# Will this change to a Trainium2 kernel pass its check?

The kernel runs 3 model parts in a row (fnetl, yuan, dsdec) on the 8 cores of one Trainium2 chip. It is written with Tile and Bass and kept as a source tree under src/, which a build step joins into one file. The check builds it, runs it in the instruction-level simulator with the race detector on, and compares the outputs with a reference. The source before the change passes.

## The change

~~~diff
--- a/src/common/constants.py
+++ b/src/common/constants.py
@@ -1,5 +1,5 @@
 import numpy as np
-from concourse import mybir
+from concourse import bass, mybir
 from src.common.stream import Load
 COPY = mybir.ActivationFunctionType.Copy
 IDENT, TURN_Y, TURN_D, CAUSAL, BLOCKS = 0, 128, 256, 384, 512
@@ -24,6 +24,11 @@
     for b in range(3):
         t[32 * b : 32 * b + 32, BLOCKS + b] = 1.0
     return t
+def own_mask(kit, row):
+    last = np.zeros((8 * 128, 1), np.float32)
+    last[7 * 128 :] = 1.0
+    table = kit.nc.inline_tensor(last, name="last_core")
+    return Load("MASK", kit.arena["MASK"], kit.arena["MASK"][:], table[bass.ds(row, 128), :])
 def vec(kit, name, first=0, count=None):
     at, blocks = VECTORS[name]
     return kit.arena["VECB"][:, at + first : at + first + (blocks if count is None else count)]
--- a/src/common/evacuate.py
+++ b/src/common/evacuate.py
@@ -1,5 +1,5 @@
 from src.common import fold
-def by_receiver(kit, s, blocks, banks, product, *, per_part, tokens):
+def by_receiver(kit, s, blocks, banks, product, *, per_part, tokens, after_part=None):
     nc, a, pe = kit.nc, kit.arena, kit.pe
     left = []
     for m in range(blocks):
@@ -17,4 +17,6 @@
         if m % per_part == per_part - 1:
             s.ends(kit.act, a[f"OUT{m // per_part}"])
             s.ends(kit.dve, a[f"OUT{m // per_part}"])
+            if after_part:
+                after_part(m // per_part)
 
--- a/src/common/exchange.py
+++ b/src/common/exchange.py
@@ -1,34 +1,41 @@
+from typing import NamedTuple
 from concourse import mybir
 from concourse.libnrt import PhysicalAddress, get_dma_mask_from_physical, logical_to_physical_core_id
 CORES = [list(range(8))]
 ARMS = 128
+class Part(NamedTuple):
+    src: object
+    dst: object
+    form: dict
+    slot: object = None
+def gather(src, dst):
+    return Part(src, dst, dict(repeat="R p f -> S p R f"))
+def scatter(src, dst):
+    return Part(src, dst, dict(rearrange="R p S f -> S p R f"))
+def to_root(src, dst, slot):
+    return Part(src, dst, {}, slot)
 class Exchange:
     def __init__(self, tc):
         self.tc = tc
-    def _send(self, parts, root=None, **form):
-        outs = [dst for _, dst in parts] + ([root[1]] if root else [])
+    def send(self, *parts):
+        outs = [part.dst for part in parts]
         with self.tc.collective(replica_groups=CORES, shared_outs=outs, sems=len(outs)) as cc:
-            steps = [
-                cc.remote_dma_broadcast_einops(dst, src, remote_sem=arrived, **form) for (src, dst), arrived in zip(parts, cc.sems)
-            ]
-            if root:
-                self._to_root(cc, cc.sems[len(parts)], *root)
-            for (_, dst), arrived, step in zip(parts, cc.sems, steps):
-                cc.wait_inc(arrived, step, acquire=[dst])
+            waits = []
+            for part, arrived in zip(parts, cc.sems):
+                if part.slot:
+                    self._to_root(cc, arrived, part)
+                else:
+                    waits.append((part, arrived, cc.remote_dma_broadcast_einops(part.dst, part.src, remote_sem=arrived, **part.form)))
+            for part, arrived, step in waits:
+                cc.wait_inc(arrived, step, acquire=[part.dst])
         self.tc.no_sync_barrier()
-    def gather(self, *parts, root=None, pattern="R p f -> S p R f"):
-        self._send(parts, root, repeat=pattern)
-    def scatter(self, *parts, root=None, pattern="R p S f -> S p R f"):
-        self._send(parts, root, rearrange=pattern)
-    def to_root(self, *root):
-        self._send((), root)
-    def _to_root(self, cc, arrived, src, dst, slot):
+    def _to_root(self, cc, arrived, part):
         for arm in self.tc.SwitchCoreId([mybir.EngineType.Pool], n=ARMS):
             rank, root = place_of(arm)
             engines = get_dma_mask_from_physical(int(arm), root.phys)
-            cc.remote_dma(slot(rank), src, remote_sem=arrived, pid=root.pnc, routing_id=root.rid, dma_engine_mask=engines)
+            cc.remote_dma(part.slot(rank), part.src, remote_sem=arrived, pid=root.pnc, routing_id=root.rid, dma_engine_mask=engines)
             if rank == 0:
-                cc.wait_inc(arrived, sum(masks_to_root(arm)), acquire=[dst])
+                cc.wait_inc(arrived, sum(masks_to_root(arm)), acquire=[part.dst])
     def on_root(self, engines):
         for arm in self.tc.SwitchCoreId(engines, n=ARMS):
             if place_of(arm)[0] == 0:
--- a/src/common/plan.py
+++ b/src/common/plan.py
@@ -7,20 +7,18 @@
     "C": 24576,
     "D": 16384,
     "F": 27648,
-    "H": 14336,
+    "H": 12288,
     "OUT": 10240,
     "IN": 10240,
     "W1": 2560,
-    "W2": 2560,
-    "W3": 1280,
-    "W4": 1280,
+    "W2": 6144,
     "W6": 4864,
     "W7": 1280,
     "W8": 1280,
     "W9": 1664,
     "W11": 4096,
     "W12": 768,
-    "W13": 3328,
+    "W13": 2304,
 }
 PLACES = {
     "CB": ("K", 0, (128, 640), bf),
@@ -38,6 +36,7 @@
     "LNR": ("K", 4320, (128, 160), f32),
     "GCR": ("K", 4960, (3, 512), bf),
     "QP": ("K", 5984, (128, 5, 3, 32), bf),
+    "MASK": ("K", 7488, (128, 1), f32),
     "ZERO": ("K", 6976, (128, 256), bf),
     "X": ("A", 0, (128, 5, 1024), bf),
     "CD": ("A", 10240, (128, 8, 1024), bf),
@@ -57,9 +56,9 @@
     "FOLD": ("H", 0, (128, 4, 256), bf),
     "VS": ("W1", 0, (128, 8, 80), f32),
     "CV": ("W2", 0, (128, 8, 80), f32),
-    "SQ": ("W3", 0, (128, 8, 80), bf),
-    "X1B0": ("W4", 0, (128, 4, 80), bf),
-    "X1B1": ("W4", 640, (128, 4, 80), bf),
+    "SQ": ("W2", 2560, (128, 8, 80), bf),
+    "X1B0": ("W2", 3840, (128, 4, 80), bf),
+    "X1B1": ("W2", 4480, (128, 4, 80), bf),
     "VB": ("W7", 0, (128, 8, 80), bf),
     "Y0T": ("W8", 0, (128, 8, 80), bf),
     "Y0G": ("F", 0, (80, 8, 1024), bf),
@@ -85,14 +84,15 @@
     "MIX": ("D", 14336, (128, 2, 320), bf),
     "X2": ("W1", 0, (128, 16, 40), f32),
     "HT": ("W2", 0, (128, 16, 40), f32),
-    "SQ2": ("W3", 0, (128, 16, 40), bf),
-    "H2T0": ("W4", 0, (128, 8, 40), bf),
-    "H2T1": ("W4", 640, (128, 8, 40), bf),
+    "SQ2": ("W2", 2560, (128, 16, 40), bf),
+    "H2T0": ("W2", 3840, (128, 8, 40), bf),
+    "H2T1": ("W2", 4480, (128, 8, 40), bf),
     "HID": ("W6", 0, (128, 6, 320), bf),
     "SG": ("W9", 0, (128, 2, 320), bf),
     "Y1T": ("W8", 0, (128, 16, 40), bf),
     "Y1R": ("W11", 0, (128, 2048), bf),
-    "Y1X": ("W12", 0, (128, 16, 24), bf),
+    "XM": ("W11", 0, (128, 16, 24), bf),
+    "P24": ("W7", 0, (128, 2, 8, 24), bf),
     "WG3": ("A", 0, (128, 16, 684), bf),
     "WU3": ("A", 21888, (128, 16, 684), bf),
     "LATT": ("B", 0, (128, 4, 3, 1024), bf),
@@ -103,22 +103,25 @@
     "ROT": ("F", 24576, (128, 3, 8, 64), bf),
     "WUK": ("H", 0, (128, 4, 256), bf),
     "WUV": ("H", 2048, (128, 4, 256), bf),
-    "WUKT": ("H", 4096, (128, 2, 512), bf),
-    "WO3": ("H", 6144, (128, 2, 2048), bf),
-    "GX": ("IN", 0, (128, 8, 384), bf),
+    "WUKT": ("B", 30720, (128, 2, 512), bf),
+    "WO3": ("H", 4096, (128, 2, 2048), bf),
+    "GX0": ("W2", 0, (128, 8, 192), bf),
+    "GX1": ("W2", 3072, (128, 8, 192), bf),
+    "X3T": ("W12", 0, (128, 16, 24), bf),
     "GO": ("OUT", 0, (128, 8, 384), bf),
     "X4": ("W1", 0, (128, 16, 24), f32),
     "HT3": ("W2", 0, (128, 16, 24), f32),
     "DR": ("W2", 0, (128, 576), f32),
-    "SQ3": ("W3", 0, (128, 16, 24), bf),
-    "H3T": ("W4", 0, (128, 16, 24), bf),
+    "SQ3": ("W2", 2560, (128, 16, 24), bf),
+    "H3T": ("W2", 3840, (128, 16, 24), bf),
     "PR": ("W6", 0, (128, 1040), bf),
     "PRT": ("W6", 2080, (128, 9, 96), bf),
     "CTX": ("W6", 3808, (128, 512), bf),
     "OS": ("W7", 0, (128, 16, 24), bf),
     "Y2T": ("W8", 0, (128, 16, 24), bf),
     "SG3": ("W9", 0, (128, 6, 24), f32),
-    "FS": ("W9", 576, (128, 16, 24), bf),
+    "FS0": ("W9", 576, (128, 8, 24), bf),
+    "FS1": ("W9", 960, (128, 8, 24), bf),
     "HID3": ("W9", 1344, (128, 6, 24), bf),
     "Y2R": ("W11", 0, (128, 2048), bf),
     "QS": ("W13", 0, (128, 8, 36), bf),
@@ -129,6 +132,6 @@
     "MX3": ("W13", 2112, (128, 2, 24), bf),
     "LNT": ("W13", 2208, (128, 5, 3), bf),
     "PD": ("W13", 2240, (128, 3), bf),
-    "LNB": ("W13", 2272, (128, 512), bf),
+    "LNB": ("D", 14592, (128, 512), bf),
 }
 
--- a/src/dsdec/config.py
+++ b/src/dsdec/config.py
@@ -7,7 +7,6 @@
 HID = 5472 // 8
 FT = [(128 * m, min(128, HID - 128 * m)) for m in range(6)]
 SCALE = 0.072168784
-LAST = 7
 ROW = 36
 ALL = ("core_a", "core_b", "hbm")
 SPEC = {
--- /dev/null
+++ b/src/dsdec/stage_enter.py
@@ -0,0 +1,21 @@
+from src.dsdec.config import KD
+def run(kit):
+    nc, a, pe, act, dve = kit.nc, kit.arena, kit.pe, kit.act, kit.dve
+    with kit.section("dsdec_enter") as s:
+        half = KD // 2
+        for part in range(2):
+            total = a.bank(part, 192)
+            for r in range(8):
+                ins = nc.tensor.matmul(total, a["CB"][:, :128], a[f"GX{part}"][:, r, :], start=r == 0, stop=r == 7)
+            line, engine = (act, nc.scalar) if part else (dve, nc.vector)
+            copy = nc.scalar.copy if part else nc.vector.tensor_copy
+            pe.hold(engine, pe.tick(ins))
+            s.ends(pe, a[f"GX{part}"])
+            x = a["X3T"][:, half * part : half * part + half, :]
+            line.tick(copy(x, total.rearrange("p (m t) -> p m t", m=half)))
+            s.ends(line, a["X3T"])
+        kit.stream.feed(20, after=(pe, pe.n))
+        s.last()
+        s.ends(pe, a["CB"])
+        s.ends_all(pe, act, dve)
+
--- a/src/dsdec/stage_ffn.py
+++ b/src/dsdec/stage_ffn.py
@@ -1,15 +1,14 @@
 from concourse import mybir
 from src.common.layout import cols, zero_tail
 from src.dsdec import small_norm
-from src.dsdec.config import B, FT, KD, LAST
+from src.dsdec.config import B, FT, KD
 ACTF, MULT = mybir.ActivationFunctionType, mybir.AluOpType.mult
 def run(kit):
     nc, a, pe, act, dve = kit.nc, kit.arena, kit.pe, kit.act, kit.dve
     with kit.section("dsdec_ffn") as s:
         ident, total = a["CB"][:, :128], a.bank(0, KD * B)
-        pe.tick(nc.tensor.matmul(total, ident, a["GX"][:, LAST, :], start=True, stop=False))
-        s.ends(pe, a["GX"])
-        kit.warm(s, 4, 4)
+        nc.tensor.matmul(total, ident, a["X3T"][:], start=True, stop=False)
+        kit.warm(s, 5, 4)
         dve.tick(zero_tail(nc.vector, a["HID3"]))
         for r in range(8):
             ins = nc.tensor.matmul(total, ident, a["GO"][:, r, :], start=False, stop=r == 7)
@@ -36,16 +35,21 @@
             gated = act.tick(nc.scalar.activation(a["SG3"][rows, m, :], gate[rows, m, :], ACTF.Silu))
             act.hold(nc.vector, gated)
             made = dve.tick(nc.vector.tensor_tensor(a["HID3"][rows, m, :], a["SG3"][rows, m, :], up[rows, m, :], MULT))
+        s.ends(pe, a["H3T"])
         dve.hold(nc.tensor, made)
-        out = a.bank(3, KD * B).rearrange("p (m t) -> p m t", m=KD)
-        for m in range(KD):
-            for k in range(len(FT)):
-                ins = nc.tensor.matmul(out[:, m, :], a["WDN"][:, k, cols(m)], a["HID3"][:, k, :], start=k == 0, stop=k == len(FT) - 1)
-        pe.hold(nc.scalar, pe.tick(ins))
-        act.tick(nc.scalar.copy(a["FS"][:], out))
-        s.ends(act, a["FS"])
+        for part in range(2):
+            out = a.bank(3 + part, KD // 2 * B).rearrange("p (m t) -> p m t", m=KD // 2)
+            for m in range(KD // 2):
+                for k in range(len(FT)):
+                    w = a["WDN"][:, k, cols(KD // 2 * part + m)]
+                    ins = nc.tensor.matmul(out[:, m, :], w, a["HID3"][:, k, :], start=k == 0, stop=k == len(FT) - 1)
+            line, engine = (act, nc.scalar) if part else (dve, nc.vector)
+            copy = nc.scalar.copy if part else nc.vector.tensor_copy
+            pe.hold(engine, pe.tick(ins))
+            line.tick(copy(a[f"FS{part}"][:], out))
+            s.ends(line, a[f"FS{part}"])
         s.last()
-        s.ends(pe, *a.get("GO", "CB", "SQ3", "ONES_B", "H3T", "WG3", "WU3", "HID3", "WDN"))
+        s.ends(pe, *a.get("X3T", "GO", "CB", "SQ3", "ONES_B", "WG3", "WU3", "HID3", "WDN"))
         s.ends(act, *a.get("SQ3", "LNR", "EPS", "SG3"))
         s.ends(dve, *a.get("X4", "HT3", "H3T", "LNR", "VECB", "SG3", "HID3"))
         s.ends_all(pe, act, dve)
--- a/src/dsdec/stage_finish.py
+++ b/src/dsdec/stage_finish.py
@@ -4,15 +4,16 @@
 def run(kit):
     nc, a, pe, act, dve = kit.nc, kit.arena, kit.pe, kit.act, kit.dve
     with kit.section("dsdec_finish") as s:
-        total = a.bank(0, KD * B)
         kit.warm(s, 4, 4)
-        for r in range(8):
-            ins = nc.tensor.matmul(total, a["CB"][:, :128], a["GX"][:, r, :], start=r == 0, stop=r == 7)
-        pe.hold(nc.vector, pe.tick(ins))
-        n = dve.tick(nc.vector.tensor_tensor(a["Y2T"][:], total.rearrange("p (m t) -> p m t", m=KD), a["X4"][:], ADD))
+        for part in range(2):
+            total, m = a.bank(part, 192), slice(KD // 2 * part, KD // 2 * part + KD // 2)
+            for r in range(8):
+                ins = nc.tensor.matmul(total, a["CB"][:, :128], a[f"IN{part}"][:, r, 0:192], start=r == 0, stop=r == 7)
+            pe.hold(nc.vector, pe.tick(ins))
+            n = dve.tick(nc.vector.tensor_tensor(a["Y2T"][:, m, :], total.rearrange("p (m t) -> p m t", m=KD // 2), a["X4"][:, m, :], ADD))
         dve.hold(nc.tensor, n)
         for half in range(2):
-            rows = a.bank(1 + half, 1024, rows=B, dtype=BF)
+            rows = a.bank(2 + half, 1024, rows=B, dtype=BF)
             for j in range(8):
                 ins = nc.tensor.transpose(rows[:, 128 * j : 128 * j + 128], a["Y2T"][:, 8 * half + j, :], a["CB"][:, :128])
             line, engine = (dve, nc.vector) if half else (act, nc.scalar)
@@ -22,7 +23,7 @@
         s.ends(act, a["Y2R"])
         s.ends(dve, a["Y2R"])
         s.last()
-        s.ends(pe, *a.get("GX", "CB", "Y2T"))
+        s.ends(pe, *a.get("IN0", "IN1", "CB", "Y2T"))
         s.ends(dve, *a.get("X4", "Y2T"))
         s.ends_all(pe, act, dve)
 
--- a/src/dsdec/stage_queries.py
+++ b/src/dsdec/stage_queries.py
@@ -1,6 +1,6 @@
 from concourse import mybir
 from src.dsdec import small_norm
-from src.dsdec.config import B, DOWN, KC, KD, LAST, SCALE
+from src.dsdec.config import B, DOWN, KC, KD, SCALE
 ACTF = mybir.ActivationFunctionType
 def contract(kit, out, weights, first, count, moving):
     for k in range(KD):
@@ -11,14 +11,13 @@
 def run(kit):
     nc, a, pe, act, dve = kit.nc, kit.arena, kit.pe, kit.act, kit.dve
     with kit.section("dsdec_queries") as s:
-        x3, h = a["GX"][:, LAST, :].rearrange("p (m t) -> p m t", m=KD), a["H3T"]
+        x3, h = a["X3T"][:], a["H3T"]
         squared = act.tick(nc.scalar.activation(a["SQ3"][:], x3, ACTF.Square))
         dve.hold(nc.tensor, small_norm.run(kit, x3, "dsdec_g_a", a.bank(7, B), squared=squared))
         heads = a.bank(0, 4 * B).rearrange("p (j t) -> p j t", j=4)
         for j, (first, count) in enumerate(((0, 128), (192, 128), (128, 64), (320, 64))):
             ins = contract(kit, heads[:count, j, :], a["WQ3"], first, count, h)
         pe.hold(nc.scalar, pe.tick(ins))
-        kit.stream.feed(20, after=(pe, 1))
         nc.scalar.copy(a["QB"][:, 0:2, :], heads[:, 0:2, :])
         raw = act.tick(nc.scalar.copy(a["QB"][:64, 2:4, :], heads[:64, 2:4, :]))
         down = a.bank(1, B, rows=DOWN)
@@ -44,7 +43,7 @@
         s.ends(dve, a["QS"])
         s.last()
         s.ends(pe, *a.get("SQ3", "ONES_B", "H3T", "WQ3", "WKV", "WUKT", "QB", "M3"))
-        s.ends(act, *a.get("GX", "SQ3", "LNR", "EPS", "QB"))
-        s.ends(dve, *a.get("GX", "HT3", "H3T", "LNR", "VECB"))
+        s.ends(act, *a.get("X3T", "SQ3", "LNR", "EPS", "QB"))
+        s.ends(dve, *a.get("X3T", "HT3", "H3T", "LNR", "VECB"))
         s.ends_all(pe, act, dve)
 
--- a/src/fnetl/stage_rows.py
+++ b/src/fnetl/stage_rows.py
@@ -5,11 +5,12 @@
 from src.fnetl import dft
 from src.fnetl.config import ROWS
 MULT = mybir.AluOpType.mult
-def run(kit, row):
+def run(kit, rank):
     nc, a, pe, act, dve = kit.nc, kit.arena, kit.pe, kit.act, kit.dve
     with kit.section("fnetl_rows") as s:
-        own = kit.ins["fnetl_x"][bass.ds(row, ROWS), :]
-        constants.start_tables(kit, nc.scalar, [Load("XO", a["XO"], a["XO"][:ROWS, :], own)])
+        own = kit.ins["fnetl_x"][bass.ds(rank * ROWS, ROWS), :]
+        mask = constants.own_mask(kit, rank * 128)
+        constants.start_tables(kit, nc.scalar, [Load("XO", a["XO"], a["XO"][:ROWS, :], own), mask])
         kit.stream.feed(until="WK")
         nc.scalar.preload_act_table_set(norm.TABLES)
         identity = constants.cast_tables(kit)
--- a/src/schedule.py
+++ b/src/schedule.py
@@ -1,8 +1,9 @@
 from concourse import mybir
+from src.common.exchange import gather, scatter, to_root
 from src.common.kit import Kit
 from src.dsdec import config as dsdec_config
 from src.dsdec import loads as dsdec_loads
-from src.dsdec import stage_attend, stage_cache, stage_out, stage_queries
+from src.dsdec import stage_attend, stage_cache, stage_enter, stage_out, stage_queries
 from src.dsdec import stage_ffn as dsdec_ffn
 from src.dsdec import stage_finish as dsdec_finish
 from src.fnetl import config as fnetl_config
@@ -25,23 +26,21 @@
     dsdec(kit)
     assert not kit.stream.pending, kit.stream.pending[0].key
 def gather_halves(kit, name):
-    kit.exchange.gather(*((flat(kit.arena[f"{name}{part}"]), kit.arena[f"IN{part}"][:]) for part in range(2)))
+    kit.exchange.send(*(gather(flat(kit.arena[f"{name}{part}"]), kit.arena[f"IN{part}"][:]) for part in range(2)))
 def scatter_parts(kit):
-    kit.exchange.scatter(*((kit.arena[f"OUT{part}"][:], kit.arena[f"IN{part}"][:]) for part in range(2)))
+    kit.exchange.send(*(scatter(kit.arena[f"OUT{part}"][:], kit.arena[f"IN{part}"][:]) for part in range(2)))
 def store(kit, out, rows):
     for _ in kit.exchange.on_root([mybir.EngineType.SP]):
         kit.nc.sync.dma_start(out, rows, max_dma_last_dim=2048)
 def fnetl(kit):
-    row = kit.nc.scalar.partition_id() * fnetl_config.ROWS
-    stage_rows.run(kit, row)
+    stage_rows.run(kit, kit.nc.scalar.partition_id())
     gather_halves(kit, "X1B")
     stage_ffn.run(kit)
     scatter_parts(kit)
     stage_norm.run(kit)
 def yuan(kit):
-    a = kit.arena
-    rows = (a["Y0R"][:80, :], a["Y0G"][:], lambda r: a["Y0G"][:, r, :])
-    kit.exchange.gather((flat(a["ZN"]), a["GZ"][:]), root=rows)
+    a, send = kit.arena, kit.exchange.send
+    send(gather(flat(a["ZN"]), a["GZ"][:]), to_root(a["Y0R"][:80, :], a["Y0G"][:], lambda r: a["Y0G"][:, r, :]))
     prepare.turn_angles(kit, 0)
     stage_attention.run(kit)
     store(kit, kit.outs[0][:, :].rearrange("(r p) f -> p r f", r=8), a["Y0G"][:])
@@ -49,25 +48,26 @@
     yuan_norm.run(kit)
     gather_halves(kit, "H2T")
     yuan_ffn.run(kit)
-    scatter_parts(kit)
+    last_rows = [gather(a["P24"][:, part].rearrange("p m t -> p (m t)"), a[f"GX{part}"][:]) for part in range(2)]
+    rows = [scatter(a[f"OUT{part}"][:], a[f"IN{part}"][:]) for part in range(2)]
+    send(last_rows[0], rows[0], last_rows[1], rows[1])
+def dsdec(kit):
+    nc, a, send = kit.nc, kit.arena, kit.exchange.send
     stage_cache.prepare_weights(kit)
-    stage_finish.run(kit)
-def dsdec(kit):
-    nc, a, exchange = kit.nc, kit.arena, kit.exchange
-    exchange.gather((flat(a["Y1X"]), a["GX"][:]))
+    stage_enter.run(kit)
+    stage_queries.run(kit)
+    send(scatter(a["QS"][:], a["GQ"][:]))
     stage_cache.turn_sequence(kit, 1)
-    stage_queries.run(kit)
-    y1 = nc.dram_tensor("y1_rows", [320, 2048], mybir.dt.bfloat16)
-    rows = (a["Y1R"][:40, :], y1[:, :], lambda r: y1[40 * r : 40 * r + 40, :])
-    exchange.scatter((a["QS"][:], a["GQ"][:]), root=rows)
     stage_cache.turn_sequence(kit, 2)
     stage_attend.run(kit)
-    exchange.scatter((a["CS"][:], a["GC"][:]))
+    send(scatter(a["CS"][:], a["GC"][:]))
+    stage_finish.run(kit)
     stage_out.run(kit)
-    exchange.gather((flat(a["OS"]), a["GO"][:]))
+    y1 = nc.dram_tensor("y1_rows", [320, 2048], mybir.dt.bfloat16)
+    send(gather(flat(a["OS"]), a["GO"][:]), to_root(a["Y1R"][:40, :], y1[:, :], lambda r: y1[40 * r : 40 * r + 40, :]))
     dsdec_ffn.run(kit)
     store(kit, kit.outs[1][:, :], y1[:, :])
-    exchange.to_root(flat(a["FS"]), a["GX"][:], lambda r: a["GX"][:, r, :])
+    send(*(to_root(flat(a[f"FS{part}"]), a[f"IN{part}"][:], lambda r, part=part: a[f"IN{part}"][:, r, 0:192]) for part in range(2)))
     dsdec_finish.run(kit)
     nc.sync.dma_start(kit.outs[2][:, :], a["Y2R"][:24, :])
 
--- a/src/yuan/config.py
+++ b/src/yuan/config.py
@@ -6,6 +6,7 @@
 HID = F // 8
 FT = [(128 * m, min(128, HID - 128 * m)) for m in range(6)]
 TT = [(0, 120), (120, 120), (240, 80)]
+LATE = 16
 SCALE = 0.088388348
 ALL = ("core_a", "core_b", "hbm")
 SPEC = {
--- a/src/yuan/stage_ffn.py
+++ b/src/yuan/stage_ffn.py
@@ -1,7 +1,7 @@
 from concourse import mybir
 from src.common import evacuate, norm
 from src.common.layout import cols, zero_tail
-from src.yuan.config import FT, KD, ROWS, T
+from src.yuan.config import FT, KD, LATE, ROWS, T
 SILU, MULT = mybir.ActivationFunctionType.Silu, mybir.AluOpType.mult
 BANKS = ((0, 1), (2, 3), (4, 5), (6, 7))
 def run(kit):
@@ -45,14 +45,20 @@
             for k in range(len(FT)):
                 if m == 0:
                     dve.hold(nc.tensor, made[k])
-                ins = nc.tensor.matmul(out, a["WDN"][:, k, cols(m)], a["HID"][:, k, :], start=k == 0, stop=k == len(FT) - 1)
-            return ins
+                nc.tensor.matmul(out, a["WDN"][:, k, cols(m)], a["HID"][:, k, :], start=k == 0, stop=False)
+            return nc.tensor.matmul(out[:, T - 24 :], a["CB"][:, :128], a["XM"][:, m, :], start=False, stop=True)
+        def last_rows(part):
+            act.hold(nc.vector)
+            dve.chain()
+            late = a[f"OUT{part}"][:, 7, :].rearrange("p (m t) -> p m t", m=8)[:, :, LATE:]
+            dve.tick(nc.vector.tensor_copy(a["P24"][:, part], late))
+            s.ends(dve, a["P24"])
         dve.hold(nc.tensor, made[2])
         kit.stream.hold(nc.tensor, "WDN")
-        evacuate.by_receiver(kit, s, KD, (4, 5, 6, 7, 0, 1, 2, 3), product, per_part=8, tokens=ROWS)
+        evacuate.by_receiver(kit, s, KD, (4, 5, 6, 7, 0, 1, 2, 3), product, per_part=8, tokens=ROWS, after_part=last_rows)
         s.last()
         s.ends(pool, a["HID"])
-        s.ends(pe, *a.get("HID", "WDN"))
+        s.ends(pe, *a.get("HID", "WDN", "XM", "CB"))
         s.ends(act, a["SG"])
         s.ends(dve, *a.get("SG", "HID"))
         s.ends_all(pe, act, dve)
--- a/src/yuan/stage_finish.py
+++ b/src/yuan/stage_finish.py
@@ -12,12 +12,7 @@
             line, engine = (act, nc.scalar) if part else (dve, nc.vector)
             copy = nc.scalar.copy if part else nc.vector.tensor_copy
             pe.hold(engine, full)
-            if part == 0:
-                kit.stream.feed(9, after=(pe, full))
             n = line.tick(copy(a["Y1T"][:, m, :], a.bank(part, 320).rearrange("p (m t) -> p m t", m=KZ)))
-            line.chain()
-            line.tick(copy(a["Y1X"][:, m, :], a["Y1T"][:, m, 16:40]))
-            s.ends(line, a["Y1X"])
             line.hold(nc.tensor, n)
             rows = a.bank(2 + part, 1024, rows=ROWS, dtype=mybir.dt.bfloat16)
             for j in range(KZ):
--- a/src/yuan/stage_norm.py
+++ b/src/yuan/stage_norm.py
@@ -1,7 +1,7 @@
 from concourse import mybir
 from src.common import fold, norm
 from src.common.constants import vec
-from src.yuan.config import D, KZ, ROWS
+from src.yuan.config import D, KZ, LATE, ROWS
 from src.yuan.enter import z_rows
 ACTF, ALU = mybir.ActivationFunctionType, mybir.AluOpType
 def run(kit):
@@ -33,9 +33,13 @@
             m, out = slice(KZ * part, KZ * part + KZ), a[f"H2T{part}"]
             dve.tick(nc.vector.tensor_tensor(out[:], a["HT"][:, m, :], norm.over(rate, KZ), ALU.mult))
             s.ends(dve, out)
+        late = a["X2"][:, :, LATE:]
+        dve.tick(nc.vector.tensor_scalar_mul(a["XM"][:], late, a["MASK"][:]))
+        dve.chain()
+        dve.tick(nc.vector.tensor_tensor(late, late, a["XM"][:], ALU.subtract))
         s.last()
         s.ends(pe, *a.get("Y0T", "SQ2", "ONES_B", "CB"))
         s.ends(act, *a.get("SQ2", "LNR", "EPS"))
-        s.ends(dve, *a.get("X2", "HT", "LNR", "VECB"))
+        s.ends(dve, *a.get("XM", "MASK", "X2", "HT", "LNR", "VECB"))
         s.ends_all(pe, act, dve)
 
~~~

## Review

The diff splits the output of dsdec/stage_ffn.py into banks 3 and 4, moves the warm bank from 4 to 5, and drops the tick on the first matmul. From that hunk: which banks, waits and engine counts stand between the first matmul on bank 0 and the copy into FS?

~~~text
$ cat -n src/dsdec/stage_ffn.py | sed -n '1,55p'
1	from concourse import mybir
2	from src.common.layout import cols, zero_tail
3	from src.dsdec import small_norm
4	from src.dsdec.config import B, FT, KD, LAST
5	ACTF, MULT = mybir.ActivationFunctionType, mybir.AluOpType.mult
6	def run(kit):
7	    nc, a, pe, act, dve = kit.nc, kit.arena, kit.pe, kit.act, kit.dve
8	    with kit.section("dsdec_ffn") as s:
9	        ident, total = a["CB"][:, :128], a.bank(0, KD * B)
10	        pe.tick(nc.tensor.matmul(total, ident, a["GX"][:, LAST, :], start=True, stop=False))
11	        s.ends(pe, a["GX"])
12	        kit.warm(s, 4, 4)
13	        dve.tick(zero_tail(nc.vector, a["HID3"]))
14	        for r in range(8):
15	            ins = nc.tensor.matmul(total, ident, a["GO"][:, r, :], start=False, stop=r == 7)
16	        x4 = total.rearrange("p (m t) -> p m t", m=KD)
17	        pe.hold(nc.scalar, pe.tick(ins))
18	        squared = act.tick(nc.scalar.activation(a["SQ3"][:], x4, ACTF.Square))
19	        act.hold(nc.vector, squared)
20	        dve.tick(nc.vector.tensor_copy(a["X4"][:], x4))
21	        dve.chain()
22	        dve.hold(nc.tensor, small_norm.run(kit, a["X4"][:], "dsdec_g_m", a.bank(7, B), squared=squared))
23	        nc.scalar.preload_act_table(ACTF.Silu)
24	        pe.hold(nc.sync)
25	        gate, up = (a.bank(bank, len(FT) * B).rearrange("p (m t) -> p m t", m=len(FT)) for bank in (1, 2))
26	        for out, name in ((gate, "WG3"), (up, "WU3")):
27	            for m, (first, count) in enumerate(FT):
28	                for k in range(KD):
29	                    ins = nc.tensor.matmul(out[:count, m, :], a[name][:, k, first : first + count], a["H3T"][:, k, :], start=k == 0, stop=k == KD - 1)
30	            if name == "WG3":
31	                pe.hold(nc.scalar, pe.tick(ins))
32	        pe.hold(nc.vector, pe.tick(ins))
33	        dve.chain()
34	        parts = ((slice(0, 128), slice(0, 5)), (slice(0, FT[5][1]), slice(5, 6)))
35	        for rows, m in parts:
36	            gated = act.tick(nc.scalar.activation(a["SG3"][rows, m, :], gate[rows, m, :], ACTF.Silu))
37	            act.hold(nc.vector, gated)
38	            made = dve.tick(nc.vector.tensor_tensor(a["HID3"][rows, m, :], a["SG3"][rows, m, :], up[rows, m, :], MULT))
39	        dve.hold(nc.tensor, made)
40	        out = a.bank(3, KD * B).rearrange("p (m t) -> p m t", m=KD)
41	        for m in range(KD):
42	            for k in range(len(FT)):
43	                ins = nc.tensor.matmul(out[:, m, :], a["WDN"][:, k, cols(m)], a["HID3"][:, k, :], start=k == 0, stop=k == len(FT) - 1)
44	        pe.hold(nc.scalar, pe.tick(ins))
45	        act.tick(nc.scalar.copy(a["FS"][:], out))
46	        s.ends(act, a["FS"])
47	        s.last()
48	        s.ends(pe, *a.get("GO", "CB", "SQ3", "ONES_B", "H3T", "WG3", "WU3", "HID3", "WDN"))
49	        s.ends(act, *a.get("SQ3", "LNR", "EPS", "SG3"))
50	        s.ends(dve, *a.get("X4", "HT3", "H3T", "LNR", "VECB", "SG3", "HID3"))
51	        s.ends_all(pe, act, dve)
~~~

The first look showed that line 32 ticks PE after the last use of H3T, and that line 40 put all of the output in bank 3, with gate on bank 1 and up on bank 2. The diff shrinks H and W13, merges W3 and W4 into W2, and moves WUKT and LNB. Which tiles share those bytes in src/common/plan.py, and how large are K, B and D?

~~~text
$ cat -n src/common/plan.py | sed -n '1,80p'
1	from concourse import mybir
2	bf, f32 = mybir.dt.bfloat16, mybir.dt.float32
3	REGIONS = {
4	    "K": 7552,
5	    "A": 44032,
6	    "B": 32768,
7	    "C": 24576,
8	    "D": 16384,
9	    "F": 27648,
10	    "H": 14336,
11	    "OUT": 10240,
12	    "IN": 10240,
13	    "W1": 2560,
14	    "W2": 2560,
15	    "W3": 1280,
16	    "W4": 1280,
17	    "W6": 4864,
18	    "W7": 1280,
19	    "W8": 1280,
20	    "W9": 1664,
21	    "W11": 4096,
22	    "W12": 768,
23	    "W13": 3328,
24	}
25	PLACES = {
26	    "CB": ("K", 0, (128, 640), bf),
27	    "ONES_B": ("K", 1280, (128, 128), bf),
28	    "IDF": ("K", 1536, (128, 128), f32),
29	    "VECB": ("K", 2048, (128, 108), bf),
30	    "YGA": ("K", 2272, (128, 16), f32),
31	    "EPS": ("K", 2336, (128, 1), f32),
32	    "TURN3": ("K", 2368, (128, 2), bf),
33	    "COS2": ("K", 2400, (128, 320), bf),
34	    "SIN2": ("K", 3040, (128, 320), bf),
35	    "M3": ("K", 3680, (128, 128), bf),
36	    "M3S": ("K", 3936, (128, 64), bf),
37	    "STAT": ("K", 4064, (128, 64), f32),
38	    "LNR": ("K", 4320, (128, 160), f32),
39	    "GCR": ("K", 4960, (3, 512), bf),
40	    "QP": ("K", 5984, (128, 5, 3, 32), bf),
41	    "ZERO": ("K", 6976, (128, 256), bf),
42	    "X": ("A", 0, (128, 5, 1024), bf),
43	    "CD": ("A", 10240, (128, 8, 1024), bf),
44	    "SD": ("A", 26624, (128, 8, 1024), bf),
45	    "CT": ("C", 0, (128, 2, 640), bf),
46	    "X1R": ("C", 0, (128, 8, 80), f32),
47	    "CTT": ("C", 2560, (128, 5, 160), bf),
48	    "PT": ("C", 4160, (128, 8, 2, 80), bf),
49	    "XO": ("C", 6720, (128, 1024), bf),
50	    "TABF": ("C", 8768, (128, 512), f32),
51	    "VECR": ("C", 10816, (128, 128), bf),
52	    "CSN": ("C", 11584, (128, 2, 3, 128), bf),
53	    "Y0R": ("C", 13120, (128, 1024), bf),
54	    "H1": ("C", 15360, (128, 4, 640), bf),
55	    "WU1": ("D", 0, (128, 8, 512), bf),
56	    "WD1": ("D", 8192, (128, 4, 1024), bf),
57	    "FOLD": ("H", 0, (128, 4, 256), bf),
58	    "VS": ("W1", 0, (128, 8, 80), f32),
59	    "CV": ("W2", 0, (128, 8, 80), f32),
60	    "SQ": ("W3", 0, (128, 8, 80), bf),
61	    "X1B0": ("W4", 0, (128, 4, 80), bf),
62	    "X1B1": ("W4", 640, (128, 4, 80), bf),
63	    "VB": ("W7", 0, (128, 8, 80), bf),
64	    "Y0T": ("W8", 0, (128, 8, 80), bf),
65	    "Y0G": ("F", 0, (80, 8, 1024), bf),
66	    "OUT0": ("OUT", 0, (128, 8, 320), bf),
67	    "OUT1": ("OUT", 5120, (128, 8, 320), bf),
68	    "IN0": ("IN", 0, (128, 8, 320), bf),
69	    "IN1": ("IN", 5120, (128, 8, 320), bf),
70	    "WG": ("A", 0, (128, 16, 688), bf),
71	    "WU": ("A", 22016, (128, 16, 688), bf),
72	    "WQ": ("B", 0, (128, 16, 256), bf),
73	    "WK": ("B", 8192, (128, 16, 256), bf),
74	    "WV": ("B", 16384, (128, 16, 256), bf),
75	    "WO": ("B", 24576, (128, 2, 2048), bf),
76	    "WDN": ("C", 0, (128, 6, 2048), bf),
77	    "ZN": ("W12", 0, (128, 8, 40), bf),
78	    "GZ": ("IN", 0, (128, 8, 320), bf),
79	    "GZC": ("IN", 5120, (128, 8, 320), bf),
80	    "PTT": ("D", 0, (128, 2, 3, 320), bf),
~~~

Lines 3-24 show K at 7552 bytes and B at 32768; ZERO ends at 6976 + 512 = 7488, where the diff puts MASK, so those two do not overlap. WO fills B from 24576 to 32768, which covers the new WUKT at 30720. The question for the rest of src/common/plan.py is which other tiles sit in B, D, IN, W2, W9, W11, W12 and W13.

~~~text
$ cat -n src/common/plan.py | sed -n '81,136p'
81	    "V": ("D", 3840, (128, 3, 256), bf),
82	    "P": ("D", 5376, (128, 2, 3, 320), bf),
83	    "QK": ("D", 9216, (128, 4, 320), bf),
84	    "AB": ("D", 11776, (128, 2, 2, 320), bf),
85	    "MIX": ("D", 14336, (128, 2, 320), bf),
86	    "X2": ("W1", 0, (128, 16, 40), f32),
87	    "HT": ("W2", 0, (128, 16, 40), f32),
88	    "SQ2": ("W3", 0, (128, 16, 40), bf),
89	    "H2T0": ("W4", 0, (128, 8, 40), bf),
90	    "H2T1": ("W4", 640, (128, 8, 40), bf),
91	    "HID": ("W6", 0, (128, 6, 320), bf),
92	    "SG": ("W9", 0, (128, 2, 320), bf),
93	    "Y1T": ("W8", 0, (128, 16, 40), bf),
94	    "Y1R": ("W11", 0, (128, 2048), bf),
95	    "Y1X": ("W12", 0, (128, 16, 24), bf),
96	    "WG3": ("A", 0, (128, 16, 684), bf),
97	    "WU3": ("A", 21888, (128, 16, 684), bf),
98	    "LATT": ("B", 0, (128, 4, 3, 1024), bf),
99	    "ROTT": ("B", 24576, (128, 3, 1024), bf),
100	    "WQ3": ("D", 0, (128, 16, 384), bf),
101	    "WKV": ("D", 12288, (128, 16, 72), bf),
102	    "LAT": ("F", 0, (128, 3, 8, 512), bf),
103	    "ROT": ("F", 24576, (128, 3, 8, 64), bf),
104	    "WUK": ("H", 0, (128, 4, 256), bf),
105	    "WUV": ("H", 2048, (128, 4, 256), bf),
106	    "WUKT": ("H", 4096, (128, 2, 512), bf),
107	    "WO3": ("H", 6144, (128, 2, 2048), bf),
108	    "GX": ("IN", 0, (128, 8, 384), bf),
109	    "GO": ("OUT", 0, (128, 8, 384), bf),
110	    "X4": ("W1", 0, (128, 16, 24), f32),
111	    "HT3": ("W2", 0, (128, 16, 24), f32),
112	    "DR": ("W2", 0, (128, 576), f32),
113	    "SQ3": ("W3", 0, (128, 16, 24), bf),
114	    "H3T": ("W4", 0, (128, 16, 24), bf),
115	    "PR": ("W6", 0, (128, 1040), bf),
116	    "PRT": ("W6", 2080, (128, 9, 96), bf),
117	    "CTX": ("W6", 3808, (128, 512), bf),
118	    "OS": ("W7", 0, (128, 16, 24), bf),
119	    "Y2T": ("W8", 0, (128, 16, 24), bf),
120	    "SG3": ("W9", 0, (128, 6, 24), f32),
121	    "FS": ("W9", 576, (128, 16, 24), bf),
122	    "HID3": ("W9", 1344, (128, 6, 24), bf),
123	    "Y2R": ("W11", 0, (128, 2048), bf),
124	    "QS": ("W13", 0, (128, 8, 36), bf),
125	    "GQ": ("W13", 576, (128, 8, 36), bf),
126	    "CS": ("W13", 1152, (128, 8, 24), bf),
127	    "GC": ("W13", 1536, (128, 8, 24), bf),
128	    "QB": ("W13", 1920, (128, 4, 24), bf),
129	    "MX3": ("W13", 2112, (128, 2, 24), bf),
130	    "LNT": ("W13", 2208, (128, 5, 3), bf),
131	    "PD": ("W13", 2240, (128, 3), bf),
132	    "LNB": ("W13", 2272, (128, 512), bf),
133	}
~~~

B holds LATT to 24576 and ROTT to 30720, so WUKT from 30720 is free of both; WKV ends at 12288 + 2304 = 14592 in D, where LNB now starts. Open: Y1R and Y2R share W11 while Y1R now leaves with the OS gather, OUT is read after its end, and bank and wait orders. From the diff's import of src.common.kit, what does warm do, and where are section, ends, hold, tick and chain defined?

~~~text
$ cat -n src/common/kit.py | sed -n '1,80p'
1	from src.common.arena import Arena
2	from src.common.exchange import Exchange
3	from src.common.lines import Line
4	from src.common.section import Section
5	from src.common.stream import Stream
6	class Kit:
7	    def __init__(self, tc, ins, outs):
8	        self.tc, self.nc, self.ins, self.outs = tc, tc.nc, ins, outs
9	        nc = tc.nc
10	        self.pe = Line(tc, nc.tensor, "pe")
11	        self.act = Line(tc, nc.scalar, "act")
12	        self.dve = Line(tc, nc.vector, "dve")
13	        self.pool = Line(tc, nc.gpsimd, "pool")
14	        self.lines = (self.pe, self.act, self.dve, self.pool)
15	        self.arena = Arena(nc)
16	        self.stream = Stream(tc)
17	        self.exchange = Exchange(tc)
18	    def section(self, name):
19	        return Section(self, name)
20	    def warm(self, s, bank, microseconds):
21	        nc, zero = self.nc, self.arena["ZERO"]
22	        for _ in range(round(microseconds / 0.11)):
23	            ins = nc.tensor.matmul(self.arena.bank(bank, 256), zero[:, :128], zero[:], start=True, stop=True)
24	        self.pe.tick(ins)
25	        s.ends(self.pe, zero)
~~~

The last lines define warm, and point to src/common/section.py and src/common/lines.py for the rest. Hazards named so far: OUT read after its ends in evacuate, early ends of H3T, Y2R overwriting Y1R before a send has read it, and the semaphores of the merged sends. What does Section register for a tile in ends, last and ends_all, as printed in src/common/section.py?

~~~text
$ cat -n src/common/section.py | sed -n '1,60p'
1	class Section:
2	    def __init__(self, kit, name):
3	        self.kit, self.done = kit, {}
4	        self.guard = kit.tc.tile_critical(name=name, done=self.done)
5	    def __enter__(self):
6	        for line in self.kit.lines:
7	            line.n = 0
8	        self.kit.arena.touched.clear()
9	        self.kit.arena.used.clear()
10	        self.kit.stream.enter(self)
11	        self.guard.__enter__()
12	        return self
13	    def ends(self, line, *tensors):
14	        self.at(line.sem, line.n, tensors)
15	    def ends_all(self, *lines):
16	        for line in lines:
17	            self.ends(line, *(self.kit.arena.banks[i] for i in sorted(self.kit.arena.touched)))
18	    def at(self, sem, value, tensors):
19	        self.done.setdefault((sem, value), []).extend(t[:] for t in tensors)
20	    def last(self):
21	        for line in self.kit.lines:
22	            if line.n:
23	                line.chain()
24	                line.tick(line.engine.nop())
25	                self.at(line.sem, line.n, ())
26	    def __exit__(self, *exc):
27	        listed = {t.name for tensors in self.done.values() for t in tensors}
28	        missing = {name for name in self.kit.arena.used if self.kit.arena.placed[name].name not in listed}
29	        assert exc[0] or not missing, f"done= leaves out {sorted(missing)}: the section would drain"
30	        for line in self.kit.lines:
31	            assert exc[0] or not line.n or (line.sem, line.n) in self.done, "last() is missing"
32	        return self.guard.__exit__(*exc)
~~~

Section registers a tile at the line's tick count when ends is called, so an early ends covers every instruction ticked by then, and H3T ends after line 32's tick. Next hazard, Y1R in W11 now sent in the OS send before Y2R overwrites W11: where does lib/concourse define collective, wait_inc and remote_dma, and what guards a source's reuse?

~~~text
$ grep -rnE 'def (collective|remote_dma|remote_dma_broadcast_einops|wait_inc|no_sync_barrier|_collective\w*)\b|shared_outs|local_sem|src_release|class \w*Collective' lib/concourse
(library or docs, not printed)
~~~

The grep showed a barrier declared at tile_rust.pyi line 824 and comments that mention sends at 672 and 828; it did not settle the reuse question. From the diff's tc.no_sync_barrier, this look at tile_rust.pyi asks who waits for a send's own completion before its source tile is written again.

~~~text
$ cat -n lib/concourse/tile_rust.pyi | sed -n '770,848p'
(library or docs, not printed)
~~~

Those lines do not settle who waits for a send before its source is rewritten, so Y1R against Y2R stays open. HT3, SQ3 and H3T now share W2 with GX0 and GX1. Which engine writes or reads each of them in src/dsdec/small_norm.py, and does it hold on fixed tick counts?

~~~text
$ cat -n src/dsdec/small_norm.py | sed -n '1,30p'
1	from concourse import mybir
2	from src.common import norm
3	from src.common.constants import vec
4	from src.dsdec.config import B, D, KD
5	ACTF, ALU = mybir.ActivationFunctionType, mybir.AluOpType
6	def run(kit, src, gain, total, *, squared):
7	    nc, a, pe, act, dve = kit.nc, kit.arena, kit.pe, kit.act, kit.dve
8	    dve.tick(nc.vector.tensor_tensor(a["HT3"][:], src, norm.along(vec(kit, gain), B), ALU.mult))
9	    act.hold(nc.tensor, squared)
10	    pe.hold(nc.scalar, pe.tick(norm.column_sum(kit, total, a["SQ3"][:])))
11	    count, rate = norm.inverse_rms(kit, total, B, D)
12	    act.hold(nc.vector, count)
13	    dve.chain()
14	    return dve.tick(nc.vector.tensor_tensor(a["H3T"][:], a["HT3"][:], norm.over(rate, KD), ALU.mult))
~~~

No fixed count: line 8 writes HT3 and line 14 H3T on DVE, and line 10 reads SQ3 on PE after act.hold; in the call from stage_ffn.py, squared comes from ACT at its line 18. The diff removes stream.feed(9) and moves feed(20), and loads MASK through start_tables. Where in src/ are feeds, loads and stream holds issued, and which code marks MASK's load?

~~~text
$ grep -rnE 'feed\(|Load\(|start_tables|stream\.(hold|at|add|put|pending|enter|now)|pending' src
src/schedule.py:26:    assert not kit.stream.pending, kit.stream.pending[0].key
src/common/section.py:10:        self.kit.stream.enter(self)
src/common/stream.py:14:        self.pending, self.tickets = [], {}
src/common/stream.py:20:            self.pending += loads
src/common/stream.py:21:    def feed(self, size=None, *, until=None, after=None):
src/common/stream.py:25:            size = sum(map(kilobytes, self.pending[: 1 + max(i for i, x in enumerate(self.pending) if x.key == until)]))
src/common/stream.py:26:        while self.pending and size >= kilobytes(self.pending[0]) - 0.01:
src/common/stream.py:27:            load = self.pending.pop(0)
src/common/constants.py:30:def start_tables(kit, engine, extra):
src/common/constants.py:33:    kit.stream.start(Load("IDF", a["IDF"], a["IDF"][:], table[:, 0:128]))
src/common/constants.py:34:    loads = [Load("TABF", a["TABF"], a["TABF"][:], table[:, 128:640])]
src/common/constants.py:36:        loads.append(Load("VECR", rows, rows[at : at + blocks, :], ins[name][:].rearrange("(r w) -> r w", w=128)))
src/common/constants.py:39:    nc, dve, a, hold = kit.nc, kit.dve, kit.arena, kit.stream.hold
src/common/constants.py:48:    kit.stream.hold(nc.vector, "TABF")
src/common/constants.py:50:    kit.stream.hold(nc.tensor, "VECR")
src/common/layout.py:8:    return [Load(place, a, a[:, i : i + step, :], whole[:, i : i + step, :]) for i in range(0, blocks, step)]
src/fnetl/stage_rows.py:12:        constants.start_tables(kit, nc.scalar, [Load("XO", a["XO"], a["XO"][:ROWS, :], own)])
src/fnetl/stage_rows.py:13:        kit.stream.feed(until="WK")
src/fnetl/stage_ffn.py:83:        kit.stream.feed(until="WV", after=(pe, 2))
src/fnetl/stage_ffn.py:84:        kit.stream.feed(24)
src/fnetl/dft.py:7:    nc, a, pe, act, dve, hold = kit.nc, kit.arena, kit.pe, kit.act, kit.dve, kit.stream.hold
src/fnetl/loads.py:6:    out = [Load(f"CT{c}", a["CT"], a["CT"][:80, c, :], ins[name][:, :]) for c, name in enumerate(("fnetl_cos_t", "fnetl_sin_t"))]
src/fnetl/loads.py:10:        out.append(Load(f"X{i}", a["X"], a["X"][:, i : i + n, :], rows))
src/fnetl/loads.py:14:            out.append(Load(f"{place}{k}", a[place], a[place][:, k : k + 2, :], rows[:, k : k + 2, :]))
src/dsdec/stage_cache.py:35:        kit.stream.aside(nc.scalar, [Load("M3S", a["M3S"], a["M3S"][8:72, :], m3)])
src/dsdec/stage_attend.py:86:        kit.stream.feed(until="WD3", after=(pe, counts[0]))
src/dsdec/loads.py:8:        out += [Load("LAT", a["LAT"], a["LAT"][:, b, t : t + 4], whole[:, t : t + 4]) for t in (0, 4)]
src/dsdec/loads.py:10:    return out + [Load("ROT", a["ROT"], a["ROT"][:], rot)]
src/dsdec/loads.py:14:        out += [Load("TURN3", t, t[32 * h : 32 * h + 32, c : c + 1], kit.ins[name][:, :].rearrange("o e -> e o")) for h in range(2)]
src/dsdec/loads.py:17:    return Load(place, kit.arena[place], kit.arena[place][:], kit.ins[name][:, :, :].rearrange("(k p) h e -> p k (h e)", k=KC))
src/dsdec/loads.py:22:    out.append(Load("GCR", a["GCR"], a["GCR"][:, :], ins["dsdec_g_c"][:].unsqueeze(0).to_broadcast([3, 512])))
src/dsdec/loads.py:24:    out += [Load("WO3", a["WO3"], a["WO3"][:, h, :], src[128 * h : 128 * h + 128, :]) for h in range(2)]
src/dsdec/loads.py:29:    out += [Load("WD3", wd, wd[:, k, :], src[128 * k : 128 * k + 128, :]) for k in range(5)]
src/dsdec/loads.py:30:    return out + [Load("WD3", wd, wd[: HID - 640, 5, :], src[640:HID, :])]
src/dsdec/stage_queries.py:21:        kit.stream.feed(20, after=(pe, 1))
src/yuan/stage_ffn.py:26:                kit.stream.feed(until="WO3", after=(pe, pe.tick(ins)))
src/yuan/stage_ffn.py:42:        kit.stream.feed(32, after=(pe, full))
src/yuan/stage_ffn.py:51:        kit.stream.hold(nc.tensor, "WDN")
src/yuan/stage_attention.py:10:        kit.stream.feed(40, after=(pe, 2))
src/yuan/stage_finish.py:16:                kit.stream.feed(9, after=(pe, full))
(46 lines in all)
~~~

The grep lists the feeds: sizes are kilobytes by stream.py line 26, and stage_attend.py line 86 feeds until WD3, and no load stays pending if WD3 is the last key. It did not show who marks MASK's load. The question for constants.py, from start_tables at line 30: on what does DVE's read of MASK wait, and does the section list MASK?

~~~text
$ cat -n src/common/constants.py | sed -n '1,70p'
1	import numpy as np
2	from concourse import mybir
3	from src.common.stream import Load
4	COPY = mybir.ActivationFunctionType.Copy
5	IDENT, TURN_Y, TURN_D, CAUSAL, BLOCKS = 0, 128, 256, 384, 512
6	MASKED = -float(2**100)
7	_BLOCKS = (
8	    ("fnetl_g_a0", 8), ("fnetl_b_a0", 8), ("fnetl_b_m0up", 4), ("fnetl_b_m0down", 8), ("fnetl_g_b0", 8), ("fnetl_b_b0", 8),
9	    ("yuan_g_a", 16), ("yuan_g_m", 16), ("dsdec_g_a", 16), ("dsdec_g_m", 16),
10	)
11	VECTORS = {}
12	ROWS = 0
13	for _name, _count in _BLOCKS:
14	    VECTORS[_name] = (ROWS, _count)
15	    ROWS += _count
16	def tables():
17	    t = np.zeros((128, 640), np.float32)
18	    t[:, :128] = np.eye(128)
19	    for e in range(128):
20	        t[(e + 64) % 128, TURN_Y + e] = -1.0 if e < 64 else 1.0
21	        half, lane = e // 64 * 64, e % 64
22	        t[half + (lane + 32) % 64, TURN_D + e] = -1.0 if lane < 32 else 1.0
23	    t[:, CAUSAL : CAUSAL + 128] = np.triu(np.full((128, 128), MASKED), 1)
24	    for b in range(3):
25	        t[32 * b : 32 * b + 32, BLOCKS + b] = 1.0
26	    return t
27	def vec(kit, name, first=0, count=None):
28	    at, blocks = VECTORS[name]
29	    return kit.arena["VECB"][:, at + first : at + first + (blocks if count is None else count)]
30	def start_tables(kit, engine, extra):
31	    a, ins, rows = kit.arena, kit.ins, kit.arena["VECR"]
32	    table = kit.nc.inline_tensor(tables(), name="tables")
33	    kit.stream.start(Load("IDF", a["IDF"], a["IDF"][:], table[:, 0:128]))
34	    loads = [Load("TABF", a["TABF"], a["TABF"][:], table[:, 128:640])]
35	    for name, (at, blocks) in VECTORS.items():
36	        loads.append(Load("VECR", rows, rows[at : at + blocks, :], ins[name][:].rearrange("(r w) -> r w", w=128)))
37	    kit.stream.aside(engine, loads + extra)
38	def cast_tables(kit):
39	    nc, dve, a, hold = kit.nc, kit.dve, kit.arena, kit.stream.hold
40	    hold(nc.vector, "IDF")
41	    identity = dve.tick(nc.vector.tensor_copy(a["CB"][:, :128], a["IDF"][:]))
42	    nc.vector.memset(a["ONES_B"][:], 1.0)
43	    nc.vector.memset(a["EPS"][:], 1e-6)
44	    nc.vector.memset(a["ZERO"][:], 0.0)
45	    return identity
46	def turn_vectors(kit, bank):
47	    nc, pe, dve, a = kit.nc, kit.pe, kit.dve, kit.arena
48	    kit.stream.hold(nc.vector, "TABF")
49	    dve.tick(nc.vector.tensor_copy(a["CB"][:, 128:640], a["TABF"][:]))
50	    kit.stream.hold(nc.tensor, "VECR")
51	    turned = a.bank(bank, ROWS, dtype=mybir.dt.bfloat16)
52	    pe.hold(nc.vector, pe.tick(nc.tensor.transpose(turned, a["VECR"][:ROWS, :], a["CB"][:ROWS, :ROWS])))
53	    dve.tick(nc.vector.tensor_copy(a["VECB"][:], turned))
54	    dve.chain()
55	    dve.tick(nc.vector.tensor_copy(a["YGA"][:], vec(kit, "yuan_g_a")))
~~~

Line 37 of constants.py passes MASK, as one of extra, to stream.aside on the scalar engine; those lines did not show what DVE waits on. The earlier grep named src/common/stream.py. This look at it asks how aside and feed attach a load to the section's done list, what semaphore counts them, and what feed's after argument holds back.

~~~text
$ cat -n src/common/stream.py | sed -n '1,70p'
1	from collections import namedtuple
2	RING = 12
3	Load = namedtuple("Load", "key target dst src")
4	Ticket = namedtuple("Ticket", "section sem value")
5	def kilobytes(load):
6	    return load.dst.free_nbytes() / 1024
7	class Stream:
8	    def __init__(self, tc):
9	        self.nc = tc.nc
10	        self.sems = [tc.alloc_semaphore(f"stream_{i}") for i in range(RING)]
11	        self.counts = [0] * RING
12	        self.turn = 0
13	        self.section = None
14	        self.pending, self.tickets = [], {}
15	        self.side, self.side_count = tc.alloc_semaphore("stream_side"), 0
16	    def enter(self, section):
17	        self.section, self.counts, self.side_count = section, [0] * RING, 0
18	    def plan(self, *lists):
19	        for loads in lists:
20	            self.pending += loads
21	    def feed(self, size=None, *, until=None, after=None):
22	        if after:
23	            after[0].hold(self.nc.sync, after[1])
24	        if until:
25	            size = sum(map(kilobytes, self.pending[: 1 + max(i for i, x in enumerate(self.pending) if x.key == until)]))
26	        while self.pending and size >= kilobytes(self.pending[0]) - 0.01:
27	            load = self.pending.pop(0)
28	            size -= kilobytes(load)
29	            self.start(load)
30	    def aside(self, engine, loads):
31	        for load in loads:
32	            engine.dma_start(load.dst, load.src).then_inc(self.side, 16)
33	        self.side_count += 16 * len(loads)
34	        for load in loads:
35	            self.section.at(self.side, self.side_count, (load.target,))
36	            self.tickets[load.key] = [Ticket(self.section, self.side, self.side_count)]
37	    def start(self, load):
38	        engine = self.nc.sync
39	        i = self.turn % RING
40	        self.turn += 1
41	        if self.counts[i]:
42	            engine.wait_ge(self.sems[i], self.counts[i])
43	        engine.dma_start(load.dst, load.src).then_inc(self.sems[i], 16)
44	        self.counts[i] += 16
45	        self.section.at(self.sems[i], self.counts[i], (load.target,))
46	        self.tickets.setdefault(load.key, []).append(Ticket(self.section, self.sems[i], self.counts[i]))
47	    def hold(self, engine, *keys):
48	        for ticket in (t for key in keys for t in self.tickets[key]):
49	            if ticket.section is self.section:
50	                engine.wait_ge(ticket.sem, ticket.value)
~~~

Lines 33-36 of stream.py put each aside load, so MASK, in the done list at the side semaphore's full count, and line 23 makes SP wait for after. The diff now runs turn_sequence(1) after stage_queries, and prepare_weights runs while GX0 and GX1 sit in W2. Which functions in src/dsdec write M3, WUKT, DR and LNB, and does another file use LAST?

~~~text
$ grep -rnE '^def |section\(|"DR"|"M3S?"|"LNB"|"WUKT"|\bLAST\b|"GX"' src/dsdec
src/dsdec/config.py:10:LAST = 7
src/dsdec/stage_out.py:3:def run(kit):
src/dsdec/stage_out.py:5:    with kit.section("dsdec_out") as s:
src/dsdec/stage_cache.py:7:def turn_tiles(kit, banks, jobs):
src/dsdec/stage_cache.py:22:def prepare_weights(kit):
src/dsdec/stage_cache.py:24:    with kit.section("dsdec_prepare") as s:
src/dsdec/stage_cache.py:25:        nc.vector.memset(a["M3S"][:], 0.0)
src/dsdec/stage_cache.py:29:        turn = nc.vector.tensor_scalar_mul(a["M3"][:64, 64:128], a["CB"][:64, TURN_D : TURN_D + 64], a["TURN3"][:64, 1:2])
src/dsdec/stage_cache.py:32:        m3, cos = a["M3"][:64, 0:64], a["TURN3"][:64, 0:1]
src/dsdec/stage_cache.py:33:        rotation = nc.vector.scalar_tensor_tensor(m3, a["CB"][:64, IDENT : IDENT + 64], cos, a["M3"][:64, 64:128], ALU.mult, ALU.add)
src/dsdec/stage_cache.py:35:        kit.stream.aside(nc.scalar, [Load("M3S", a["M3S"], a["M3S"][8:72, :], m3)])
src/dsdec/stage_cache.py:36:        s.at(kit.stream.side, kit.stream.side_count, (a["M3"],))
src/dsdec/stage_cache.py:37:        jobs = [(a["WUKT"][:, h, :], [a["WUK"][:, k, 128 * h : 128 * h + 128] for k in range(KC)], 128) for h in range(2)]
src/dsdec/stage_cache.py:41:        s.ends(act, *a.get("WUKT", "LATT", "ROTT"))
src/dsdec/stage_cache.py:42:        s.ends(dve, *a.get("WUKT", "LATT", "ROTT", "QP", "M3", "M3S", "TURN3"))
src/dsdec/stage_cache.py:44:def sequence_jobs(kit, b):
src/dsdec/stage_cache.py:50:def turn_sequence(kit, b):
src/dsdec/stage_cache.py:52:    with kit.section(f"dsdec_turn{b}") as s:
src/dsdec/stage_ffn.py:4:from src.dsdec.config import B, FT, KD, LAST
src/dsdec/stage_ffn.py:6:def run(kit):
src/dsdec/stage_ffn.py:8:    with kit.section("dsdec_ffn") as s:
src/dsdec/stage_ffn.py:10:        pe.tick(nc.tensor.matmul(total, ident, a["GX"][:, LAST, :], start=True, stop=False))
src/dsdec/stage_ffn.py:11:        s.ends(pe, a["GX"])
src/dsdec/stage_finish.py:4:def run(kit):
src/dsdec/stage_finish.py:6:    with kit.section("dsdec_finish") as s:
src/dsdec/stage_finish.py:10:            ins = nc.tensor.matmul(total, a["CB"][:, :128], a["GX"][:, r, :], start=r == 0, stop=r == 7)
src/dsdec/stage_finish.py:25:        s.ends(pe, *a.get("GX", "CB", "Y2T"))
src/dsdec/small_norm.py:6:def run(kit, src, gain, total, *, squared):
src/dsdec/stage_attend.py:8:def scores(kit, half):
src/dsdec/stage_attend.py:17:def new_score(kit):
src/dsdec/stage_attend.py:25:def softmax(kit, counts):
src/dsdec/stage_attend.py:47:def context(kit, done, fresh):
src/dsdec/stage_attend.py:74:                p, lat = prt[:MINE, t, 32 * b : 32 * b + 32], a["LNB"][:MINE, :]
src/dsdec/stage_attend.py:77:def run(kit):
src/dsdec/stage_attend.py:79:    with kit.section("dsdec_attend") as s:
src/dsdec/stage_attend.py:105:        s.ends(pe, *a.get("QP", "LATT", "ROTT", "GQ", "CB", "LNB", "M3S", "LNT", "PR", "PD", "PRT", "LAT", "CTX"))
src/dsdec/stage_attend.py:106:        s.ends(act, *a.get("DR", "STAT", "EPS", "PR", "PRT", "CTX"))
src/dsdec/stage_attend.py:107:        s.ends(dve, *a.get("GQ", "QP", "LNB", "GCR", "LNT", "STAT", "PR", "PD", "PRT", "CB"))
src/dsdec/loads.py:4:def cache(kit):
src/dsdec/loads.py:11:def angles(kit):
(59 lines in all)
~~~

The grep showed M3 and WUKT written in prepare_weights (stage_cache.py lines 29-42), ahead of stage_queries, DR and LNB listed in stage_attend.py lines 105-107, and LAST used in stage_ffn.py among the 40 lines printed of 59; the other matches were cut off. Y1R against Y2R, the matmul stop on a column range and the collective's semaphores stay open. Does the check pass?

## Verdict

1. The change adds x2 of the last core inside the FFN product, gathers P24 into GX0 and GX1, moves yuan's finish after attention, and repacks tiles.
2. Memory: ZERO ends at 6976 + 512 = 7488, where MASK starts; ROTT ends at 24576 + 6144 = 30720, where WUKT starts; WKV ends at 12288 + 2304 = 14592, where LNB starts. Each neighbour is clear. GX0 and GX1 fill W2; DR, also in W2, is listed in stage_attend.py line 106, after stage_enter.
3. H3T's earlier end is safe: section.py line 14 uses the count at the call, and stage_ffn.py line 32 ticks PE after the last read. small_norm.py lines 8-14 hold on returned counts, so the removed tick shifts nothing.
4. MASK: stream.py lines 33-36 list it at the full side count.
5. M3 and WUKT come from prepare_weights, not turn_sequence(1), so moving queries ahead is safe there.
6. Loads: sizes are kilobytes, and stage_attend.py line 86 feeds until WD3. The order of the list was not read.
7. Open: the wait between the send of Y1R and Y2R's write in W11, which weighs most; Tile likely tracks the send's own completion. Also open: the matmul stop on only 24 columns, P24's read of OUT after its ends, H2T sends against GX1, and the semaphores of the merged sends. No read line makes one fire, so a pass is likely.

Forecast: passes.

## The check

~~~text
tile_stack_fnetl_yuan_dsdec.py: 41 modules, 1745 lines
Relative error of output 0 in the simulator: 2.731e-03
Relative error of output 1 in the simulator: 6.265e-03
Relative error of output 2 in the simulator: 7.225e-03
1 passed
~~~

## What the pass rests on

The check passed, with relative errors of 2.731e-03, 6.265e-03 and 7.225e-03. That result does not show why. P24 is copied on DVE from an OUT half that by_receiver fills, after act.hold(nc.vector) and dve.chain(). From that hunk, which engine writes which columns of OUT in src/common/evacuate.py, and does any other hold already order ACT's writes before DVE's copy?

~~~text
$ cat -n src/common/evacuate.py | sed -n '1,30p'
1	from src.common import fold
2	def by_receiver(kit, s, blocks, banks, product, *, per_part, tokens, after_part=None):
3	    nc, a, pe = kit.nc, kit.arena, kit.pe
4	    left = []
5	    for m in range(blocks):
6	        bank = banks[m % len(banks)]
7	        if m >= len(banks):
8	            line, count = left[m - len(banks)]
9	            line.hold(nc.tensor, count)
10	        out = a.bank(bank, 8 * tokens)
11	        ins = product(m, out)
12	        line, engine = (kit.dve, nc.vector) if m % 2 else (kit.act, nc.scalar)
13	        copy = nc.vector.tensor_copy if m % 2 else nc.scalar.copy
14	        pe.hold(engine, pe.tick(ins))
15	        part = fold.part_view(kit, m // per_part, per_part)
16	        left.append((line, line.tick(copy(part[:, :, m % per_part, :], out.rearrange("p (s t) -> p s t", s=8)))))
17	        if m % per_part == per_part - 1:
18	            s.ends(kit.act, a[f"OUT{m // per_part}"])
19	            s.ends(kit.dve, a[f"OUT{m // per_part}"])
20	            if after_part:
21	                after_part(m // per_part)
~~~

The copy into P24 rests on act.hold(nc.vector) in last_rows, whose default count is not given there. The import in src/common/kit.py points to src/common/lines.py. What count does hold wait for when none is passed, and on what does chain wait in that file?

~~~text
$ cat -n src/common/lines.py | sed -n '1,30p'
1	class Line:
2	    def __init__(self, tc, engine, name):
3	        self.engine = engine
4	        self.sem = tc.alloc_semaphore(f"line_{name}")
5	        self.n = 0
6	    def tick(self, instruction):
7	        instruction.then_inc(self.sem, 1)
8	        self.n += 1
9	        return self.n
10	    def hold(self, engine, count=None):
11	        engine.wait_ge(self.sem, self.n if count is None else count)
12	    def chain(self):
13	        self.engine.wait_ge(self.sem, self.n)
~~~

Line 12 of evacuate.py gives even m to ACT and odd m to DVE, and lines 7-9 make PE hold on an earlier copy from m = 8 on, so they order nothing of ACT before DVE in the first half. By lines.py lines 11-13 act.hold(nc.vector) waits for ACT's full count, and chain for DVE's own. Does the kernel race without that hold?

In src/yuan/stage_ffn.py, last_rows copies the last receiver's columns of an OUT half into P24 on DVE. Lines 12-16 of evacuate.py let ACT write blocks 0, 2, 4 and 6 of OUT0 and DVE the odd ones. dve.chain() covers DVE's own writes, and DVE's wait on PE for block 7 says nothing of ACT's copies. The act.hold(nc.vector) alone in last_rows waits for ACT's count. Without it DVE should read OUT0 with no order after ACT's write, a data race.

~~~diff
--- a/src/yuan/stage_ffn.py
+++ b/src/yuan/stage_ffn.py
@@ -48,7 +48,6 @@
                 nc.tensor.matmul(out, a["WDN"][:, k, cols(m)], a["HID"][:, k, :], start=k == 0, stop=False)
             return nc.tensor.matmul(out[:, T - 24 :], a["CB"][:, :128], a["XM"][:, m, :], start=False, stop=True)
         def last_rows(part):
-            act.hold(nc.vector)
             dve.chain()
             late = a[f"OUT{part}"][:, 7, :].rearrange("p (m t) -> p m t", m=8)[:, :, LATE:]
             dve.tick(nc.vector.tensor_copy(a["P24"][:, part], late))
~~~

The build should succeed, and the run should stop with a RaceCondition between ACT's copy into OUT0 and DVE's tensor_copy from OUT0 into P24 in src/yuan/stage_ffn.py, likely on several workers.

~~~text
tile_stack_fnetl_yuan_dsdec.py: 41 modules, 1744 lines
E   concourse.bass_interp.WorkerRaceCondition: Worker process crashed during simulation: 1 (exit code 1), 2 (exit code 1), 3 (exit code 1), 4 (exit code 1), 5 (exit code 1), 6 (exit code 1), 7 (exit code 1), 8 (exit code 1)
E   Worker 1 raised bass_rust.RaceCondition: Single-core race (core 0)
E   READ(timed_kernel/OUT0_741) without proper synchronization with prior op WRITE(timed_kernel/OUT0_741) which is Activation instruction #109, but this READ is only synchronized with Activation instructions through #108.
E   Prior Instruction I-2126 : ACT TensorCopy wait:S[DMAHOSTGEN2_88]>=48 out=[dt.bfloat16@timed_kernel/OUT0_741_set:[[2560, 128], [320, 8], [1, 40]]] in=[dt.float32@bank4_set:[[512, 128], [1, 320]]]  update:S[line_act]++1 layer=timed_kernel
E   Current Instruction I-2192 : DVE TensorCopy wait:S[line_dve]>=117 out=[dt.bfloat16@timed_kernel/P24_2191_set:[[384, 128], [1, 192]]] in=[dt.bfloat16@timed_kernel/OUT0_741_set+2256:[[2560, 128], [40, 8], [1, 24]]]  update:S[line_dve]++1 layer=timed_kernel
E   Prior WRITE AP: PhysicalAccessPattern(ap=[[2560, 128], [320, 8], [1, 40]], offset=0, dtype=dt.bfloat16, dynamic_ap_info=None, memref='timed_kernel/OUT0_741', memsetref='timed_kernel/OUT0_741_set', shape_register=None, bass_ap=None)
E   Current READ AP: PhysicalAccessPattern(ap=[[2560, 128], [40, 8], [1, 24]], offset=2256, dtype=dt.bfloat16, dynamic_ap_info=None, memref='timed_kernel/OUT0_741', memsetref='timed_kernel/OUT0_741_set', shape_register=None, bass_ap=None)
E   Shadow view of prior WRITE:833
E   Shadow view of current READ:1179
E   Prior Instruction Traceback:
E     File "test_sim_stack_fnetl_yuan_dsdec.py", line 1161, in test_tile_stack_fnetl_yuan_dsdec
E       _rtest()
E     File "test_sim_stack_fnetl_yuan_dsdec.py", line 867, in test_tile_stack_fnetl_yuan_dsdec
E       _ret = tile_stack_fnetl_yuan_dsdec_kernel(tc, ins, outs)
E     File "src/main.py:5, in tile_stack_fnetl_yuan_dsdec_kernel
E       schedule__run(tc, ins, outs)
E     File "src/schedule.py:25, in schedule__run
E       schedule__yuan(kit)
E     File "src/schedule.py:50, in schedule__yuan
E       yuan_stage_ffn__run(kit)
E     File "src/yuan/stage_ffn.py:57, in yuan_stage_ffn__run
E       common_evacuate__by_receiver(kit, s, yuan_config__KD, (4, 5, 6, 7, 0, 1, 2, 3), product, per_part=8, tokens=yuan_config__ROWS, after_part=last_rows)
E     File "src/common/evacuate.py:16, in common_evacuate__by_receiver
E       left.append((line, line.tick(copy(part[:, :, m % per_part, :], out.rearrange("p (s t) -> p s t", s=8)))))
E   Current Instruction Traceback:
E     File "test_sim_stack_fnetl_yuan_dsdec.py", line 1161, in test_tile_stack_fnetl_yuan_dsdec
E       _rtest()
E     File "test_sim_stack_fnetl_yuan_dsdec.py", line 867, in test_tile_stack_fnetl_yuan_dsdec
E       _ret = tile_stack_fnetl_yuan_dsdec_kernel(tc, ins, outs)
E     File "src/main.py:5, in tile_stack_fnetl_yuan_dsdec_kernel
E       schedule__run(tc, ins, outs)
E     File "src/schedule.py:25, in schedule__run
E       schedule__yuan(kit)
E     File "src/schedule.py:50, in schedule__yuan
E       yuan_stage_ffn__run(kit)
E     File "src/yuan/stage_ffn.py:57, in yuan_stage_ffn__run
E       common_evacuate__by_receiver(kit, s, yuan_config__KD, (4, 5, 6, 7, 0, 1, 2, 3), product, per_part=8, tokens=yuan_config__ROWS, after_part=last_rows)
E     File "src/common/evacuate.py:21, in common_evacuate__by_receiver
E       after_part(m // per_part)
E     File "src/yuan/stage_ffn.py:53, in last_rows
E       dve.tick(nc.vector.tensor_copy(a["P24"][:, part], late))
E   caused by RuntimeError: in instruction I-2192: OpDebugInfo(OpDebugInfoData { op_name: None, tensorizer_id: None, filename: Some("tile_stack_fnetl_yuan_dsdec.py"), lineno: Some(1610), bass_funcname: Some("yuan_stage_ffn__run.<locals>.last_rows"), kernel_name: Some("test_tile_stack_fnetl_yuan_dsdec:timed_kernel"), 
E   (The other workers' errors are in this exception's `raised`, and on stderr.)
1 failed
~~~

## Why

In src/yuan/stage_ffn.py, last_rows copies columns of each OUT half into P24 on DVE. By src/common/evacuate.py lines 12-16, ACT writes the even blocks of OUT and DVE the odd ones; dve.chain() waits on line_dve, and act.hold(nc.vector) adds the wait on line_act. With that hold removed, the run stopped in a RaceCondition: DVE's read of OUT0, waiting for line_dve>=117, was synchronized with ACT only through #108, while the prior write was #109. The runs isolate this hold alone; the order of Y1R and Y2R in W11, the partial matmul stop and the merged sends' semaphores were not tested separately. To carry away: in these runs, DVE's read of OUT0 after ACT's write held with the wait on ACT's count and raced once that wait was removed, though the wait on DVE's own count stayed.

Read before the verdict: src/dsdec/stage_ffn.py:1-55, src/common/plan.py:1-80, src/common/plan.py:81-136, src/common/kit.py:1-80, src/common/section.py:1-60, lib/concourse/tile_rust.pyi:770-848, src/dsdec/small_norm.py:1-30, src/common/constants.py:1-70, src/common/stream.py:1-70.
